# Will this change to a Trainium2 kernel pass its check?

The kernel runs 3 model parts in a row (switch, bloom560, glmedge) on the 8 cores of one Trainium2 chip. It is written with Tile and Bass and kept as a source tree under src/, which a build step joins into one file. The check builds it, runs it in the instruction-level simulator with the race detector on, and compares the outputs with a reference. The source before the change passes.

## The change

~~~diff
--- a/src/bloom560/attention.py
+++ b/src/bloom560/attention.py
@@ -38,20 +38,18 @@
         return spread(self.k.a.mix2[64 * (g % 2) : 64 * (g % 2) + 64, :, 64 * (g // 2) : 64 * (g // 2) + 64], i, n, turned)
 def attention(k):
     one, two = Projection(k, 0, (1, 0, 5, 7)), Projection(k, 1, (1, 3, 3, 3))
-    first, second = range(3), range(3, 6)
-    one.project(K)
-    one.take(K)
-    one.project(Q)
-    one.take(Q)
-    one.project(V, first)
+    for m in (K, Q, V):
+        one.project(m, 0)
+    for m in (K, Q, V):
+        one.project(m, 1)
+        one.take(m)
     Attention(k, (one, two)).run({
-        (1, "score"): lambda: (one.project(V, second), one.take(V)),
-        (2, "score"): lambda: two.project(K, first), (2, "turn"): one.turn,
-        (3, "score"): lambda: (two.project(K, second), two.take(K)),
-        (3, "mix"): lambda: two.project(Q, first, one.ticks[Q]),
-        (4, "turn"): lambda: two.project(Q, second), (5, "score"): lambda: two.take(Q),
-        (5, "turn"): lambda: two.project(V, first, two.ticks[K]),
-        (6, "turn"): lambda: two.project(V, second), (7, "score"): lambda: two.take(V),
+        (1, "turn"): one.turn, (2, "score"): lambda: two.project(K, 0),
+        (3, "score"): lambda: (two.project(K, 1), two.take(K)),
+        (3, "mix"): lambda: two.project(Q, 0, one.ticks[Q]),
+        (4, "turn"): lambda: two.project(Q, 1), (5, "score"): lambda: two.take(Q),
+        (5, "turn"): lambda: two.project(V, 0, two.ticks[K]),
+        (6, "turn"): lambda: two.project(V, 1), (7, "score"): lambda: two.take(V),
         (8, "score"): two.turn,
     })
 
--- a/src/bloom560/front.py
+++ b/src/bloom560/front.py
@@ -25,7 +25,7 @@
         for t in range(3):
             last = nc.tensor.transpose(zt[:, 128 * t : 128 * t + 128], a.z2[:, 3 * i + t :: KIN], a.ident[:])
         k.pe.wait(eng, k.pe(last))
-        out = a.z2t[:, :, 3 * i : 3 * i + 3, :].rearrange("p c k j -> p k c j")
-        counter(copy(out, zt.rearrange("p (k c j) -> p k c j", k=3, c=2)))
-    warm(k, 4, 12)
+        out = a.z2t[:, :, 3 * i : 3 * i + 3, :].rearrange("p b k j -> p k b j")
+        counter(copy(out, zt.rearrange("p (k b j) -> p k b j", k=3, b=4)))
+    warm(k, 4, 8)
 
--- a/src/bloom560/plan.py
+++ b/src/bloom560/plan.py
@@ -9,10 +9,10 @@
     **stack(W0 + 57_344, ("alibi2", [2, 1024], F32), end=WU2),
     **stack(
         A0,
-        ("y0b", [768], BF), ("z2", [768], BF), ("z2t", [2, 6, 64], BF), ("qa2", [1024], BF), ("qb2", [1024], BF), ("k2", [1024], BF),
+        ("y0b", [768], BF), ("z2", [768], BF), ("z2t", [4, 6, 32], BF), ("qa2", [1024], BF), ("qb2", [1024], BF), ("k2", [1024], BF),
         ("vt2", [1024], BF), ("v2", [8, 2, 65], BF), ("nat2", [4, 64], BF), end=A0 + 22_016,
     ),
-    **stack(A0 + 22_016, ("zall2_0", [8, 6, 64], BF), ("zall2_1", [8, 6, 64], BF), ("mix2", [8, 128], BF), ("got2", [8, 128], BF)),
+    **stack(A0 + 22_016, *((f"zall2_{b}", [8, 6, 32], BF) for b in range(4)), ("mix2", [8, 128], BF), ("got2", [8, 128], BF)),
     **stack(A0 + 4608, ("h3p", [8, 128], BF), ("pp_0", [512], BF), ("pp_1", [512], BF), ("pr_0", [512], BF), ("pr_1", [512], BF), end=A0 + 22_016),
     **stack(A0 + 22_016, ("hid2", [32, 128], BF), ("h3t", [8, 128], BF), ("z3", [1024], BF)),
     **stack(A0 + 38_944, ("y1b_0", [512], BF), ("y1b_1", [512], BF), ("brow2", [2, 1024], BF), end=A0 + 45_088),
--- a/src/bloom560/qkv.py
+++ b/src/bloom560/qkv.py
@@ -5,15 +5,15 @@
 class Projection:
     def __init__(self, k, c, banks):
         self.k, self.c, self.banks, self.ticks, self.projected = k, c, banks, {}, {}
-        self.z = (k.a.zall2_1 if c else k.a.zall2_0)[:]
-    def project(self, m, steps=range(KIN), free=()):
+        self.z = ((k.a.zall2_0, k.a.zall2_1), (k.a.zall2_2, k.a.zall2_3))[c]
+    def project(self, m, b, free=()):
         a, nc = self.k.a, self.k.nc
         for counter, tick in free:
             counter.wait(nc.tensor, tick)
-        bank, z = a.bank(self.banks[m]), self.z.rearrange("p r k (b j) -> p k b r j", b=2)
-        for t in steps:
-            last = nc.tensor.matmul(bank.rearrange("p (b r j) -> p b r j", b=2, r=8), a.wqkv2[:, t, m, :], z[:, t, :, :, :], start=t == 0, stop=t == KIN - 1)
-        if steps[-1] == KIN - 1:
+        out = a.bank(self.banks[m])[:, 256 * b : 256 * b + 256].rearrange("p (r j) -> p r j", r=8)
+        for t in range(KIN):
+            last = nc.tensor.matmul(out, a.wqkv2[:, t, m, :], self.z[b][:, :, t, :], start=t == 0, stop=t == KIN - 1)
+        if b:
             self.projected[m] = self.k.pe(last)
     def take(self, m):
         k, a, c, v, s = self.k, self.k.a, self.c, self.k.nc.vector, self.k.nc.scalar
--- a/src/bloom560/sections.py
+++ b/src/bloom560/sections.py
@@ -29,7 +29,7 @@
 def attend(k):
     with section(
         k, "bloom_attention",
-        pe="ps ident wqkv2 zall2_0 zall2_1 vt2 qa2 qb2 k2 p2 pt2 v2 nat2 zeros",
+        pe="ps ident wqkv2 zall2_0 zall2_1 zall2_2 zall2_3 vt2 qa2 qb2 k2 p2 pt2 v2 nat2 zeros",
         act="ps zeros bias2 qa2 vt2 v2 s2 negm2 p2 pt2 mix2",
         dve="ps bias2 qa2 qb2 k2 v2 alibi2 negm2 s2 pt2 rec2 nat2 mix2",
         pool="pick3 sum3",
@@ -37,7 +37,7 @@
         glm_front.constants(k)
         touch(k, pe="wqkv2", act="qa2 vt2 v2 p2", dve="k2 qb2 s2 mix2")
         prepare.pad(k)
-        warm(k, 3, 10)
+        warm(k, 3, 4)
         rest(k, "z2t")
         load.load_up(k, (3,))
         load.load_row_biases(k)
--- a/src/schedule.py
+++ b/src/schedule.py
@@ -19,8 +19,8 @@
         exchange(k, [(a.back_in[:], a.back[:])], rearrange=ROWS, sizes=dict(j=16))
         fallback(k, read_flag(k))
         bloom.begin(k)
-        halves = enumerate((a.zall2_0, a.zall2_1))
-        exchange(k, [(out[:].rearrange("p r k t -> p r (k t)"), a.z2t[:, c, :, :].rearrange("p k t -> p (k t)")) for c, out in halves], repeat="R p f -> S p R f")
+        quarters = enumerate((a.zall2_0, a.zall2_1, a.zall2_2, a.zall2_3))
+        exchange(k, [(out[:].rearrange("p r k t -> p r (k t)"), a.z2t[:, b, :, :].rearrange("p k t -> p (k t)")) for b, out in quarters], repeat="R p f -> S p R f")
         bloom.attend(k)
         y0.own()
         exchange(k, [(a.got2[:], a.mix2[:])], rearrange=HEADS)
~~~

## Review

The change splits the z exchange into four quarter tiles, reorders the first batch's projections and moves one.turn earlier. What does src/bloom560/attention.py hold before the change, and which banks and ticks does it use?

~~~text
$ cat -n src/bloom560/attention.py | sed -n '1,75p'
1	from src.bloom560.qkv import K, Q, TURNED, V, Projection
2	from src.common.softmax import Units, spread
3	class Attention(Units):
4	    order = [(0, range(0, 4)), (1, range(0, 4)), (0, range(4, 8)), (1, range(7, 3, -1))]
5	    units = [(h, i, 128 * i + 128) for h, tiles in order for i in tiles]
6	    on_dve = (1, 3, 5, 7, 9, 13)
7	    fill = range(10, 16)
8	    def __init__(self, k, projections):
9	        super().__init__(k)
10	        a, self.projections = k.a, projections
11	        self.key, self.values = a.k2, a.v2
12	        self.s, self.p, self.pt, self.nat, self.negm, self.rec, self.back = a.s2, a.p2, a.pt2, a.nat2, a.negm2, a.rec2, a.ident
13	    def wait_for(self, c, *what):
14	        for m in what:
15	            for counter, tick in self.projections[c].ticks[m]:
16	                counter.wait(self.k.nc.tensor, tick)
17	    def score(self, u):
18	        if u % 8 == 0:
19	            self.wait_for(u // 8, Q, K)
20	        if u == 9:
21	            self.wait_for(1, TURNED)
22	        super().score(u)
23	    def turn(self, u, *only):
24	        if u == 1:
25	            self.wait_for(0, V)
26	        super().turn(u, *only)
27	    def mix(self, u):
28	        if u % 8 == 0:
29	            self.wait_for(u // 8, TURNED)
30	        super().mix(u)
31	    def q(self, head, tile):
32	        return (self.k.a.qb2 if head else self.k.a.qa2)[:, 128 * tile : 128 * tile + 128]
33	    def bias(self, head, tile, n):
34	        return self.k.a.alibi2[:, head, 1024 - n : 1024]
35	    def weights(self, p, j):
36	        return p[:, 128 * j : 128 * j + 128]
37	    def sent(self, g, i, n, turned, on_act):
38	        return spread(self.k.a.mix2[64 * (g % 2) : 64 * (g % 2) + 64, :, 64 * (g // 2) : 64 * (g // 2) + 64], i, n, turned)
39	def attention(k):
40	    one, two = Projection(k, 0, (1, 0, 5, 7)), Projection(k, 1, (1, 3, 3, 3))
41	    first, second = range(3), range(3, 6)
42	    one.project(K)
43	    one.take(K)
44	    one.project(Q)
45	    one.take(Q)
46	    one.project(V, first)
47	    Attention(k, (one, two)).run({
48	        (1, "score"): lambda: (one.project(V, second), one.take(V)),
49	        (2, "score"): lambda: two.project(K, first), (2, "turn"): one.turn,
50	        (3, "score"): lambda: (two.project(K, second), two.take(K)),
51	        (3, "mix"): lambda: two.project(Q, first, one.ticks[Q]),
52	        (4, "turn"): lambda: two.project(Q, second), (5, "score"): lambda: two.take(Q),
53	        (5, "turn"): lambda: two.project(V, first, two.ticks[K]),
54	        (6, "turn"): lambda: two.project(V, second), (7, "score"): lambda: two.take(V),
55	        (8, "score"): two.turn,
56	    })
~~~

attention.py shows wait_for(0, V) before turn(1), first batch banks (1, 0, 5, 7), second (1, 3, 3, 3). Open hazards: the turn bank of one.turn against score, the V tick wait, and accumulation per half bank. What do project, take and turn in qkv.py do?

~~~text
$ cat -n src/bloom560/qkv.py | sed -n '1,70p'
1	from src.bloom560.config import KIN
2	from src.common.arena import BF
3	from src.common.kernel import ACTF, ALU
4	Q, K, V, TURNED = range(4)
5	class Projection:
6	    def __init__(self, k, c, banks):
7	        self.k, self.c, self.banks, self.ticks, self.projected = k, c, banks, {}, {}
8	        self.z = (k.a.zall2_1 if c else k.a.zall2_0)[:]
9	    def project(self, m, steps=range(KIN), free=()):
10	        a, nc = self.k.a, self.k.nc
11	        for counter, tick in free:
12	            counter.wait(nc.tensor, tick)
13	        bank, z = a.bank(self.banks[m]), self.z.rearrange("p r k (b j) -> p k b r j", b=2)
14	        for t in steps:
15	            last = nc.tensor.matmul(bank.rearrange("p (b r j) -> p b r j", b=2, r=8), a.wqkv2[:, t, m, :], z[:, t, :, :, :], start=t == 0, stop=t == KIN - 1)
16	        if steps[-1] == KIN - 1:
17	            self.projected[m] = self.k.pe(last)
18	    def take(self, m):
19	        k, a, c, v, s = self.k, self.k.a, self.c, self.k.nc.vector, self.k.nc.scalar
20	        cols, bank, head_a, head_b = slice(512 * c, 512 * c + 512), a.bank(self.banks[m]), slice(0, 64), slice(64, 128)
21	        if m == V:
22	            k.pe.wait(s, self.projected[V])
23	            self.ticks[V] = [(k.act, k.act(s.activation(a.vt2[:, cols], bank, ACTF.Identity, bias=a.bias2[:, 2:3])))]
24	            return
25	        k.pe.wait(v, self.projected[m])
26	        if m == K:
27	            self.ticks[K] = [(k.dve, k.dve(v.tensor_scalar(a.k2[:, cols], bank, a.bias2[:, 1:2], None, op0=ALU.add)))]
28	            return
29	        k.pe.wait(s, self.projected[Q])
30	        one = k.act(s.activation(a.qa2[head_a, cols], bank[head_a, :], ACTF.Identity, bias=a.bias2[head_a, 3:4], scale=0.125))
31	        two = k.dve(v.tensor_scalar(a.qb2[head_b, cols], bank[head_b, :], a.bias2[head_b, 0:1], 0.125, op0=ALU.add, op1=ALU.mult))
32	        self.ticks[Q] = [(k.act, one), (k.dve, two)]
33	    def turn(self):
34	        k, a, c, nc = self.k, self.k.a, self.c, self.k.nc
35	        for counter, tick in self.ticks[V]:
36	            counter.wait(nc.tensor, tick)
37	        vt = a.bank(self.banks[TURNED], dtype=BF)[:, 0:512]
38	        for i in range(4):
39	            last = nc.tensor.transpose(vt[:, 128 * i : 128 * i + 128], a.vt2[:, 512 * c + 128 * i : 512 * c + 128 * i + 128], a.ident[:])
40	        k.pe.wait(nc.scalar, k.pe(last))
41	        out = a.v2[:, 4 * c : 4 * c + 4, :, 0:64]
42	        self.ticks[TURNED] = [(k.act, k.act(nc.scalar.copy(out, vt.rearrange("p (i h e) -> p i h e", i=4, h=2))))]
~~~

The banks and waits of the attention order are known from attention.py, not yet the order of score, turn and mix with the hooks. Which banks do they use in src/common/softmax.py?

~~~text
$ cat -n src/common/softmax.py | sed -n '1,80p'
1	from src.common.arena import BF
2	from src.common.kernel import ACTF, ALU
3	from src.common.warm import warm
4	COLUMNS = (slice(0, 65), slice(65, 130))
5	def spread(half, i, n, turned):
6	    if n == 4:
7	        return [(half.rearrange("p s (b j) -> p b s j", b=2), turned.rearrange("p (b s j) -> p b s j", b=2, s=8))]
8	    pairs, at = [], 0
9	    while n:
10	        m, b, s = 2 - i % 2 if n > 1 else 1, i // 2, 4 * (i % 2)
11	        pairs.append((half[:, s : s + 4 * m, 32 * b : 32 * b + 32], turned[:, at : at + 128 * m].rearrange("p (s j) -> p s j", j=32)))
12	        i, n, at = i + m, n - m, at + 128 * m
13	    return pairs
14	class Units:
15	    key = values = s = p = pt = nat = negm = rec = back = None
16	    units = on_dve = ()
17	    fill = ()
18	    def __init__(self, k):
19	        self.k, self.t, self.last = k, {}, len(self.units) - 1
20	    def wait(self, engine, *key):
21	        counter, tick = self.t[key]
22	        counter.wait(engine, tick)
23	    def place(self, u):
24	        return self.units[u][1] % 4
25	    def mixed(self, u):
26	        return (6 + u // 4 % 2 if u < self.last else 7 - u // 4 % 2), self.place(u)
27	    def halves(self, u):
28	        n = self.units[u][2] // 128
29	        mid = (n + 1) // 2 if u == self.last else n
30	        return [(i, lo, hi, bank) for i, lo, hi, bank in ((0, 0, mid, 4 + u % 2), (1, mid, n, 0)) if lo < hi]
31	    def score(self, u):
32	        k, nc, (head, tile, n) = self.k, self.k.nc, self.units[u]
33	        if u >= 2:
34	            self.wait(nc.tensor, "max", u - 2)
35	        out = k.a.bank(2 * (u % 2), 2)
36	        if u in self.fill:
37	            warm(k, 2 * (u % 2), 1)
38	        for x in range(0, n, 512):
39	            last = nc.tensor.matmul(out[:, x : min(n, x + 512)], self.q(head, tile), self.key[:, x : min(n, x + 512)], start=True, stop=True)
40	        self.t["score", u] = k.pe, k.pe(last)
41	    def maximum(self, u):
42	        k, v, (head, tile, n) = self.k, self.k.nc.vector, self.units[u]
43	        self.wait(v, "score", u)
44	        if u >= 2:
45	            self.wait(v, "exp", u - 2, 0)
46	        self.t["max", u] = k.dve, k.dve(v.tensor_tensor_reduce(
47	            out=self.s[:, u % 2, 0:n], in0=k.a.bank(2 * (u % 2), 2)[:, 0:n], in1=self.bias(head, tile, n), scale=-1.0, scalar=3.0e38,
48	            op0=ALU.add, op1=ALU.min, accum_out=self.negm[:, u : u + 1],
49	        ))
50	    def exp(self, u):
51	        k, s = self.k, self.k.nc.scalar
52	        self.wait(s, "max", u)
53	        if u >= 2:
54	            self.wait(s, "turn", u - 2, 0)
55	        for i, lo, hi, _ in self.halves(u):
56	            x = slice(128 * lo, 128 * hi)
57	            self.t["exp", u, i] = k.act, k.act(s.activation(self.p[:, u % 2, x], self.s[:, u % 2, x], ACTF.Exp, bias=self.negm[:, u : u + 1], scale=-1.0))
58	    def turn(self, u, only=slice(None)):
59	        k, nc = self.k, self.k.nc
60	        for i, lo, hi, bank in self.halves(u)[only]:
61	            self.wait(nc.tensor, "exp", u, i)
62	            if u >= 2:
63	                self.wait(nc.tensor, *(("max", u - 1) if i else ("copy", u - 2, 0)))
64	            for j in range(lo, hi):
65	                last = nc.tensor.transpose(k.a.bank(bank, dtype=BF)[:, 128 * (j - lo) : 128 * (j - lo) + 128], self.weights(self.p[:, u % 2, :], j), k.a.ident[:])
66	            self.t["turn", u, i] = k.pe, k.pe(last)
67	    def copy(self, u):
68	        k, nc = self.k, self.k.nc
69	        on_dve = u in self.on_dve or u == self.last
70	        eng, c, copy = (nc.vector, k.dve, nc.vector.tensor_copy) if on_dve else (nc.scalar, k.act, nc.scalar.copy)
71	        for i, lo, hi, bank in self.halves(u):
72	            self.wait(eng, "turn", u, i)
73	            if u >= 2 and not i:
74	                self.wait(eng, "mix", u - 2)
75	            self.t["copy", u, i] = c, c(copy(self.pt[:, u % 2, 128 * lo : 128 * hi], k.a.bank(bank, dtype=BF)[:, 0 : 128 * (hi - lo)]))
76	    def mix(self, u):
77	        k, nc, (bank, place), taken = self.k, self.k.nc, self.mixed(u), COLUMNS[self.units[u][0]]
78	        if u % 4 == 0 and u >= 8:
79	            self.wait(nc.tensor, "sent", u - 8)
80	        if u == self.last:
~~~

score uses bank(2*(u%2), 2), turn uses 4 + u%2, mix waits for a TURNED tick at u = 0. The hook order was not in those lines. Where does run place the hooks relative to score, turn, mix?

~~~text
$ cat -n src/common/softmax.py | sed -n '76,150p'
76	    def mix(self, u):
77	        k, nc, (bank, place), taken = self.k, self.k.nc, self.mixed(u), COLUMNS[self.units[u][0]]
78	        if u % 4 == 0 and u >= 8:
79	            self.wait(nc.tensor, "sent", u - 8)
80	        if u == self.last:
81	            self.wait(nc.tensor, "sent", u - 7)
82	        out, v, n = k.a.bank(bank)[:, 128 * place : 128 * place + 65], self.values[:].rearrange("p j h e -> p j (h e)"), self.units[u][2] // 128
83	        for i, lo, hi, _ in self.halves(u):
84	            self.wait(nc.tensor, "copy", u, i)
85	            for j in range(lo, hi):
86	                last = nc.tensor.matmul(out, self.pt[:, u % 2, 128 * j : 128 * j + 128], v[:, j, taken], start=j == 0, stop=j == n - 1)
87	        self.t["mix", u] = k.pe, k.pe(last)
88	    def places(self, first, n):
89	        lo = min(self.mixed(u)[1] for u in range(first, first + n))
90	        return slice(lo, lo + n)
91	    def normalize(self, first, n):
92	        k, v, at = self.k, self.k.nc.vector, self.places(first, n)
93	        out = k.a.bank(self.mixed(first)[0]).rearrange("p (u e) -> p u e", u=4)[:, at, :]
94	        self.wait(v, "mix", first + n - 1)
95	        k.dve.wait(v, k.dve(v.reciprocal(self.rec[:, at], out[:, :, 64])))
96	        self.t["nat", first] = k.dve, k.dve(v.tensor_tensor(self.nat[:, at, :], out[:, :, 0:64], self.rec[:, at].unsqueeze(2).broadcast_to([128, n, 64]), op=ALU.mult))
97	    def send(self, first, n, on_act=False):
98	        k, nc, at, head = self.k, self.k.nc, self.places(first, n), self.units[first][0]
99	        self.wait(nc.tensor, "nat", first)
100	        turned = k.a.bank(self.mixed(first)[0], dtype=BF)[0:64, 0:512]
101	        for u in range(at.start, at.stop):
102	            last = nc.tensor.transpose(turned[:, 128 * u : 128 * u + 128], self.nat[:, u, :], self.back[:])
103	        eng, c = (nc.scalar, k.act) if on_act else (nc.vector, k.dve)
104	        k.pe.wait(eng, k.pe(last))
105	        for out, in_ in self.sent(first // 4, at.start, n, turned[:, 128 * at.start : 128 * at.stop], on_act):
106	            last = self.deliver(eng, head, out, in_, on_act)
107	        self.t["sent", first] = c, c(last)
108	    def deliver(self, eng, head, out, in_, on_act):
109	        return eng.copy(out, in_) if on_act else eng.tensor_copy(out, in_)
110	    def run(self, beside):
111	        n = self.last + 1
112	        for step in range(n):
113	            at = lambda place: beside[step, place]() if (step, place) in beside else None
114	            self.score(step)
115	            self.maximum(step)
116	            if step >= 1:
117	                self.exp(step - 1)
118	            at("score")
119	            if step >= 2:
120	                self.turn(step - 2)
121	                self.copy(step - 2)
122	            at("turn")
123	            if step >= 3:
124	                self.mix(step - 3)
125	            at("mix")
126	            if step % 4 == 2 and step >= 6:
127	                self.normalize(step - 6, 4)
128	            if step % 4 == 3 and step >= 7:
129	                self.send(step - 7, 4, on_act=step == n - 1)
130	        self.exp(n - 1)
131	        self.turn(n - 2)
132	        self.copy(n - 2)
133	        self.turn(n - 1, slice(0, 1))
134	        self.mix(n - 3)
135	        self.turn(n - 1, slice(1, 2))
136	        self.copy(n - 1)
137	        warm(self.k, 1, 1)
138	        self.mix(n - 2)
139	        self.normalize(n - 4, 3)
140	        self.mix(n - 1)
141	        self.send(n - 4, 3, on_act=True)
142	        self.normalize(n - 1, 1)
143	        self.send(n - 1, 1)
144	        warm(self.k, 1, 5)
~~~

The banks in softmax.py and qkv.py are read; the exchange is still unread. Which lines of src name zall2, z2t, exchange, rest, or touch?

~~~text
$ grep -rnE 'zall2|z2t|def exchange|def rest|def touch|def section|def warm|exchange\(' src
src/bloom560/sections.py:16:        act="ps zeros y0b mv2 z2t",
src/bloom560/sections.py:19:        touch(k, pe="comb", act="z2t", dve="y0b z2")
src/bloom560/sections.py:27:        finished(k, k.dve, "z2t")
src/bloom560/sections.py:32:        pe="ps ident wqkv2 zall2_0 zall2_1 vt2 qa2 qb2 k2 p2 pt2 v2 nat2 zeros",
src/bloom560/sections.py:41:        rest(k, "z2t")
src/bloom560/front.py:28:        out = a.z2t[:, :, 3 * i : 3 * i + 3, :].rearrange("p c k j -> p k c j")
src/bloom560/plan.py:12:        ("y0b", [768], BF), ("z2", [768], BF), ("z2t", [2, 6, 64], BF), ("qa2", [1024], BF), ("qb2", [1024], BF), ("k2", [1024], BF),
src/bloom560/plan.py:15:    **stack(A0 + 22_016, ("zall2_0", [8, 6, 64], BF), ("zall2_1", [8, 6, 64], BF), ("mix2", [8, 128], BF), ("got2", [8, 128], BF)),
src/bloom560/qkv.py:8:        self.z = (k.a.zall2_1 if c else k.a.zall2_0)[:]
src/schedule.py:15:        exchange(k, [(a.got1a[0:64], a.mix1a[0:64]), (a.got1b[64:128], a.mix1b[64:128])], rearrange=HEADS)
src/schedule.py:17:        exchange(k, [(a.sent_in[:], a.sent[:])], rearrange=ROWS, sizes=dict(j=16))
src/schedule.py:19:        exchange(k, [(a.back_in[:], a.back[:])], rearrange=ROWS, sizes=dict(j=16))
src/schedule.py:22:        halves = enumerate((a.zall2_0, a.zall2_1))
src/schedule.py:23:        exchange(k, [(out[:].rearrange("p r k t -> p r (k t)"), a.z2t[:, c, :, :].rearrange("p k t -> p (k t)")) for c, out in halves], repeat="R p f -> S p R f")
src/schedule.py:26:        exchange(k, [(a.got2[:], a.mix2[:])], rearrange=HEADS)
src/schedule.py:45:        exchange(k, parts, y1.moves(1), lambda: y1.store(1), last, y2.moves(), rearrange="R (S j) f -> S (R j) f", sizes=dict(j=16))
src/common/warm.py:2:def warm(k, bank, n):
src/common/warm.py:6:def touch(k, pe="", act="", dve="", bank=7, spare=6):
src/common/stream.py:28:def rest(k, name):
src/common/order.py:19:def section(k, name, **uses):
src/common/exchange.py:6:def exchange(k, parts, early=(), stored=None, then=None, moves=(), **pattern):
~~~

The hooks run after exp(step-1), after copy(step-2) and after mix(step-3), so one.turn at (1, "turn") precedes mix(0) at step 3. With Q, K, V = 0, 1, 2, batch two uses banks 1, 3, 3. Grep named the exchange file: how does it queue and signal four parts?

~~~text
$ cat -n src/common/exchange.py | sed -n '1,60p'
1	from contextlib import contextmanager
2	from concourse import mybir
3	from concourse.replica_groups import get_cc_xor_peer_info
4	from src.common.arena import BF
5	from src.common.kernel import CORES
6	def exchange(k, parts, early=(), stored=None, then=None, moves=(), **pattern):
7	    n, sent = len(parts), k.nc.gpsimd.remote_dma_broadcast_local_sem_inc * len(parts)
8	    outs = [out for out, _ in parts] + [every for _, every, _ in (*early, *moves)]
9	    with k.tc.collective(replica_groups=CORES, shared_outs=outs, sems=len(outs) + 1) as cc:
10	        local, sems = cc.sems[0], cc.sems[1:]
11	        if early:
12	            send_to_rank0(k, cc, early, sems[n:])
13	        if stored:
14	            on_rank0(k, stored)
15	        for (out, in_), sem in zip(parts, sems):
16	            inc = cc.remote_dma_broadcast_einops(out, in_, remote_sem=sem, local_sem=local, **pattern)
17	            cc.wait_inc(sem, inc, acquire=[out])
18	        if then:
19	            then()
20	            send_to_rank0(k, cc, moves, sems[n + len(early) :])
21	        cc.wait_inc(local, sent, acquire_for_writing=[in_ for _, in_ in parts], block_collective=True)
22	class Relay:
23	    def __init__(self, k, cc):
24	        self.k, self.cc, self.sems = k, cc, list(cc.sems)
25	    def take(self, n):
26	        taken, self.sems = self.sems[:n], self.sems[n:]
27	        return taken
28	    def swap(self, pairs, moves=()):
29	        cc, sems = self.cc, self.take(len(pairs) + len(moves))
30	        for arm in self.k.tc.SwitchCoreId([mybir.EngineType.Pool], n=128):
31	            peer, back = (get_cc_xor_peer_info(x, 1, node_id_4=arm.node_id_4) for x in (arm.logical, arm.logical ^ 1))
32	            for (out, in_), sem in zip(pairs, sems):
33	                cc.remote_dma(out, in_, remote_sem=sem, pid=peer.peer_pid, routing_id=peer.peer_routing_id, dma_engine_mask=peer.peer_dma_mask)
34	            for (out, _), sem in zip(pairs, sems):
35	                cc.wait_inc(sem, back.peer_dma_mask.bit_count(), acquire=[out])
36	            move(cc, arm, moves, sems[len(pairs) :])
37	    def gather(self, out, in_, **pattern):
38	        local, sem = self.take(2)
39	        self.cc.wait_inc(sem, self.cc.remote_dma_broadcast_einops(out, in_, remote_sem=sem, local_sem=local, **pattern), acquire=[out])
40	        self.cc.wait_inc(local, self.k.nc.gpsimd.remote_dma_broadcast_local_sem_inc, acquire_for_writing=[in_], block_collective=True)
41	    def move(self, moves):
42	        send_to_rank0(self.k, self.cc, moves, self.take(len(moves)))
43	@contextmanager
44	def relay(k, outs, gathers=1):
45	    with k.tc.collective(replica_groups=CORES, shared_outs=outs, sems=len(outs) + gathers, stream="swap") as cc:
46	        yield Relay(k, cc)
47	def on_rank0(k, work, *engines):
48	    for arm in k.tc.SwitchCoreId([mybir.EngineType.SP, *engines], n=128):
49	        if arm.logical % 8 == 0:
50	            work()
51	def send_to_rank0(k, cc, moves, sems):
52	    for arm in k.tc.SwitchCoreId([mybir.EngineType.Pool], n=128):
53	        move(cc, arm, moves, sems)
54	def move(cc, arm, moves, sems):
55	    rank = arm.logical % 8
56	    if rank:
57	        peer = get_cc_xor_peer_info(arm.logical, rank, node_id_4=arm.node_id_4)
58	        for (part, _, place), sem in zip(moves, sems):
59	            cc.remote_dma(place(rank), part, remote_sem=sem, pid=peer.peer_pid, routing_id=peer.peer_routing_id, dma_engine_mask=peer.peer_dma_mask)
60	    else:
~~~

plan.py line 15 places the zall2 tiles at A0 + 22_016; its neighbours are unread. Which tiles share those bytes?

~~~text
$ cat -n src/bloom560/plan.py | sed -n '1,60p'
1	from src.common.arena import A0, BF, F32, W0, WO2, WQ2, WU2, stack
2	PLAN = {
3	    **{f"wu2_{c}": (WU2 + at, [2, 2048], BF) for c, at in enumerate((0, 8192, 24_576, 32_768))},
4	    **{f"wd2_{c}": (at, [4, 1024], BF) for c, at in enumerate((WU2 + 40_960, WU2 + 49_152, W0, W0 + 8192))},
5	    **stack(WO2, ("wo2", [8, 1024], BF)),
6	    **stack(WQ2, ("wraw2", [3, 6, 128], BF), ("wqkv2", [6, 3, 128], BF), end=A0),
7	    **stack(WU2 + 16_384, ("wext2", [3, 6, 128], BF), end=WU2 + 21_504),
8	    **stack(W0 + 40_960, ("s2", [2, 1024], F32), ("p2", [2, 1024], BF), ("pt2", [2, 1024], BF), end=W0 + 57_344),
9	    **stack(W0 + 57_344, ("alibi2", [2, 1024], F32), end=WU2),
10	    **stack(
11	        A0,
12	        ("y0b", [768], BF), ("z2", [768], BF), ("z2t", [2, 6, 64], BF), ("qa2", [1024], BF), ("qb2", [1024], BF), ("k2", [1024], BF),
13	        ("vt2", [1024], BF), ("v2", [8, 2, 65], BF), ("nat2", [4, 64], BF), end=A0 + 22_016,
14	    ),
15	    **stack(A0 + 22_016, ("zall2_0", [8, 6, 64], BF), ("zall2_1", [8, 6, 64], BF), ("mix2", [8, 128], BF), ("got2", [8, 128], BF)),
16	    **stack(A0 + 4608, ("h3p", [8, 128], BF), ("pp_0", [512], BF), ("pp_1", [512], BF), ("pr_0", [512], BF), ("pr_1", [512], BF), end=A0 + 22_016),
17	    **stack(A0 + 22_016, ("hid2", [32, 128], BF), ("h3t", [8, 128], BF), ("z3", [1024], BF)),
18	    **stack(A0 + 38_944, ("y1b_0", [512], BF), ("y1b_1", [512], BF), ("brow2", [2, 1024], BF), end=A0 + 45_088),
19	    **stack(
20	        A0 + 47_136,
21	        ("colv", [70], F32), ("ba2", [6], BF), ("bx2", [6], BF), ("negm2", [16], F32), ("rec2", [8], F32), ("bias2", [4], F32), ("st2", [4, 6], F32), ("mv2", [2], F32), ("shift2", [1], F32), end=A0 + 48_160,
22	    ),
23	}
~~~

Four quarters of 8*6*32*2 = 3072 bytes fill the same 12288. The attention section also calls prepare.pad. What does pad in src/bloom560/prepare.py write, and on which engine?

~~~text
$ grep -rnE . src/bloom560/prepare.py
1:from src.bloom560.config import BIG, KIN
2:from src.common import columns
3:from src.common.arena import BF
4:from src.common.kernel import ACTF, ALU
5:def zero(k):
6:    a, g = k.a, k.nc.gpsimd
7:    return k.pool(g.memset(a.wext2[:, :, 4:6, :], 0.0))
8:def pad(k):
9:    a, v = k.a, k.nc.vector
10:    k.act.wait(v, k.act.n)
11:    v.memset(a.qa2[64:128, :], 0.0)
12:    v.memset(a.qb2[0:64, :], 0.0)
13:    k.dve(v.memset(a.v2[:, :, :, 64:65], 1.0))
14:def alongside(k):
15:    a, g, v, s, pool, dve, act = k.a, k.nc.gpsimd, k.nc.vector, k.nc.scalar, k.pool, k.dve, k.act
16:    ints = a.alibi2[:, 1, :].bitcast(a.counti.dtype)
17:    pool.wait(v, pool(g.iota(ints, pattern=[[1, 1024]], base=-896, channel_multiplier=-1)))
18:    dve.wait(v, dve(v.tensor_scalar_mul(a.alibi2[:, 0, :], ints, columns.slope(a, 0))))
19:    yield
20:    scaled = dve(v.tensor_scalar_mul(a.alibi2[:, 1, :], ints, columns.slope(a, 1)))
21:    yield
22:    dve.wait(g, scaled)
23:    for h in range(2):
24:        out = a.alibi2[:, h, :]
25:        last = g.affine_select(out=out, in_=out, pattern=[[-1, 1024]], compare_op=ALU.is_ge, fill=-BIG, base=896, channel_multiplier=1)
26:    pool(last)
27:    scaled = None
28:    for t in range(KIN + 1):
29:        if scaled is not None:
30:            act.wait(v, scaled)
31:            out = a.wqkv2[0:43, t - 1, :, :]
32:            dve(v.scalar_tensor_tensor(out, a.wext2[0:43, :, t - 1, :], columns.ext(a, "bloom560_g_a", t - 1), out, op0=ALU.mult, op1=ALU.add))
33:        if t < KIN:
34:            scaled = act(s.activation(a.wqkv2[:, t, :, :], a.wraw2[:, :, t, :], ACTF.Copy, scale=columns.six(a, "bloom560_g_a", t)))
35:        yield
36:def bias_sums(k):
37:    nc, a = k.nc, k.a
38:    columns.turn(k, a.bank(7))
39:    for m in range(3):
40:        out = a.bank(5)[:, m : m + 1]
(52 lines in all)
~~~

pad writes qa2, qb2 and v2 on nc.vector with a dve tick. The PSUM start rule is open: a half bank starts while the other half holds finished sums. How does the interpreter in lib treat start for regions of a bank?

~~~text
$ grep -rnE 'zero_region|pending_zero|pending zero|zero region|accumulat.*(bank|psum)|(start flag|start=True)' lib/concourse
(library or docs, not printed)
~~~

exchange asks for len(outs) + 1 semaphores, now 5 for the quarters. The five semaphores of this exchange are still to be compared with those of other exchanges. Which lines set PIECES, stack, ps, bank and the semaphores of the kernel?

~~~text
$ grep -rnE 'PIECES|def stack|def bank|alloc_semaphore|sems=|A0 ?=|"ps"' src
src/bloom560/sections.py:87:        finished(k, k.act, "ps", "hid2", "cols", "part2", "pq3")
src/bloom560/sections.py:106:        finished(k, k.dve, "pp_1", "ps")
src/bloom560/sections.py:117:        finished(k, k.dve, "y1b_0", "ps")
src/schedule.py:43:        parts = [(getattr(a, f"parts3_{n}")[:], getattr(a, f"part3_{n}")[:]) for n in range(len(glm_mlp.PIECES))]
src/common/arena.py:7:A0 = 158_208
src/common/arena.py:25:        self.ps = nc.alloc_psum_tensor("ps", [128, 4096], F32)
src/common/arena.py:31:    def bank(self, b, n=1, dtype=F32):
src/common/arena.py:34:def stack(base, *items, end=BYTES):
src/common/stream.py:5:        self.ring = [tc.alloc_semaphore(f"load{i}") for i in range(RING)]
src/common/order.py:4:        self.sem, self.engine, self.n = tc.alloc_semaphore(name), engine, 0
src/common/exchange.py:9:    with k.tc.collective(replica_groups=CORES, shared_outs=outs, sems=len(outs) + 1) as cc:
src/common/exchange.py:45:    with k.tc.collective(replica_groups=CORES, shared_outs=outs, sems=len(outs) + gathers, stream="swap") as cc:
src/common/kernel.py:13:        self.bunch = tc.alloc_semaphore("bunch")
src/glmedge/config.py:4:PIECES = (slice(0, 512), slice(512, 1024), slice(1024, 1536), slice(1536, 1792), slice(1792, 2048))
src/glmedge/sections.py:20:    with section(k, "glm_sum", pe="ps same16 parts3_0 parts3_1 parts3_2 parts3_3 parts3_4 pick3 y1b_0 y1b_1", act="ps", dve="ps"):
src/glmedge/mlp.py:5:from src.glmedge.config import FT, KT, PIECES
src/glmedge/mlp.py:55:    for n, cols in enumerate(PIECES):
src/glmedge/mlp.py:67:    return [(getattr(k.a, f"y2_{n}")[rows(n), :], cols) for n, cols in enumerate(PIECES)]
src/glmedge/mlp.py:69:    return k.a.bank(n % 2)[rows(n), 0 : PIECES[n].stop - PIECES[n].start]
src/glmedge/mlp.py:71:    cols, y1b = slice(PIECES[n].start % 1024, (PIECES[n].stop - 1) % 1024 + 1), (k.a.y1b_0, k.a.y1b_1)
src/glmedge/plan.py:2:from src.glmedge.config import PIECES
src/glmedge/plan.py:6:    **stack(A0 + 22_016, *((f"{name}_{n}", [p.stop - p.start], BF) for name in ("part3", "parts3") for n, p in enumerate(PIECES))),
src/glmedge/plan.py:10:    **stack(WU2 + 24_576, ("y2all", [2048], BF), *((f"y2_{n}", [p.stop - p.start], BF) for n, p in enumerate(PIECES))),
~~~

grep pointed to lib/concourse/kernels/einsum.py 599 for what start=True clears, which decides whether a second half of a bank wipes the first. What exactly do these lines state?

~~~text
$ cat -n lib/concourse/kernels/einsum.py | sed -n '592,612p'
(library or docs, not printed)
~~~

The comment at einsum.py 599 to 601 says that a matmul's start=True resets the has_written bits of the whole 2KB bank it lands in but leaves the data, so a finished half should survive. exchange.py 21 waits out the local count. The capacity of the send ring stays open but is likely harmless. Does the changed kernel pass?

## Verdict

1. The change splits z2t and zall2 into four blocks of 32 columns, projects by half bank, and moves one.take(V) and one.turn earlier.
2. Bytes: four tiles of 8*6*32*2 = 3072 equal two of 6144 (plan.py 15), so mix2 stays put. Block b at columns 256*b keeps the old (b r j) order of qkv.py 15.
3. PSUM: a half finishes before the other starts; start=True resets the bank's has_written bits, not its data (comment at einsum.py 599-601). take follows the second half's tick.
4. Batch one uses banks 1, 0, 5, 7 for Q, K, V, TURNED. score(0) waits for Q and K, turn(1) for V (attention.py 18-25). Bank 7 is next written by mix(4), after mix(0) waited for TURNED.
5. one.turn at step 1 follows take(V) and precedes mix(0) at step 3. In the run, ACT runs exp(0) first, which needs max(0) and score(0): no cycle. pad's v2 column is other bytes, and score waits for the later DVE tick.
6. Batch two keeps its steps: bank 1 waits for one.ticks[Q], bank 3 for two.ticks[K].
7. Exchange: one semaphore per quarter; the local count scales with len(parts) (exchange.py 7-21). All four tiles stand in the pe list.
8. Open, weighing most: the capacity of the send rings and rules on 384-byte pieces were not read. The last exchange sends five parts, so failure is unlikely.

Forecast: passes.

## The check

~~~text
tile_stack_switch_bloom560_glmedge.py: 40 modules, 1916 lines
Relative error of output 0 in the simulator: 4.141e-03
Relative error of output 1 in the simulator: 6.897e-03
Relative error of output 2 in the simulator: 7.866e-03
1 passed
~~~

## What the pass rests on

The check passed, so the open point on send rings and 384-byte pieces did not fail it, though their limits remain unread. Safety likely rests on the tick of the second half. Which lines of qkv.py now set and await projected?

~~~text
$ grep -rnE 'if b:|projected|def project|start=' src/bloom560/qkv.py
7:        self.k, self.c, self.banks, self.ticks, self.projected = k, c, banks, {}, {}
9:    def project(self, m, b, free=()):
15:            last = nc.tensor.matmul(out, a.wqkv2[:, t, m, :], self.z[b][:, :, t, :], start=t == 0, stop=t == KIN - 1)
16:        if b:
17:            self.projected[m] = self.k.pe(last)
22:            k.pe.wait(s, self.projected[V])
25:        k.pe.wait(v, self.projected[m])
29:        k.pe.wait(s, self.projected[Q])
~~~

Line 17, under the condition of line 16, records the tick after the second half, and lines 22, 25 and 29 wait for it before the bank is read. If the tick is recorded after the first half instead, does the race detector report the read of the second half?

Lines 16 and 17 of qkv.py give projected[m] the PE tick of the second half, so that take reads a whole bank of 512 columns only when columns 256 to 511 are written. With the condition turned round, the tick belongs to the first half. The counts stay positive and each wait can be met, but in project(K, 1) followed by take(K) the DVE read of bank 0 is ordered only behind the matmuls of zall2_0. Nothing then orders it with the PE writes of the second half: a data race.

~~~diff
--- a/src/bloom560/qkv.py
+++ b/src/bloom560/qkv.py
@@ -13,7 +13,7 @@
         out = a.bank(self.banks[m])[:, 256 * b : 256 * b + 256].rearrange("p (r j) -> p r j", r=8)
         for t in range(KIN):
             last = nc.tensor.matmul(out, a.wqkv2[:, t, m, :], self.z[b][:, :, t, :], start=t == 0, stop=t == KIN - 1)
-        if b:
+        if not b:
             self.projected[m] = self.k.pe(last)
     def take(self, m):
         k, a, c, v, s = self.k, self.k.a, self.c, self.k.nc.vector, self.k.nc.scalar
~~~

The build should succeed, and the simulator should stop with a data race (RaceCondition) on PSUM tensor ps between a PE matmul of qkv.py line 15 and a take read in qkv.py, likely the K read on DVE at line 27.

~~~text
tile_stack_switch_bloom560_glmedge.py: 40 modules, 1916 lines
E   concourse.bass_interp.WorkerRaceCondition: Worker process crashed during simulation: 1 (exit code 1), 2 (exit code 1), 3 (exit code 1), 5 (exit code 1), 6 (exit code 1), 8 (exit code 1)
E   Worker 1 raised bass_rust.PsumBankConflict: PSUM bank conflict (core 0): PE WRITE(ps) and the earlier DVE READ(ps) both use PSUM bank 0, partitions 0-31, and nothing orders them: the earlier instruction is DVE instruction #163 and engine PE is only synchronized with DVE instructions through #154. Two engines may not access one 2048-byte PSUM bank within the same 32-partition quadrant at the same time, reads included and whether or not their bytes overlap (here partitions 0-127 on DVE and 0-127 on PE): the bank is one single-ported RAM per partition and the hardware does not arbitrate. On trn2 the NEFF runs to completion and NRT reports TRAINIUM_NC_ERROR_TYPE_PSUM_COLLISION (NRT_EXEC_COMPLETED_WITH_ERR, code 1004), a colliding read can return corrupted data and a colliding Activation or DVE write is mostly dropped; measured for every pairing of a PE write, an Activation read or write and a DVE read or write in one block, clean across quadrants and across banks. Order the two with a semaphore wait, or put them on different banks. (neuron-cc's scheduler fences such pairs, in a pass 
E   Prior Instruction I-1977 : DVE TensorScalarPtr wait:S[pe]>=93 out=[dt.bfloat16@timed_kernel/k2_200_set:[[1024, 128], [1, 512]]] in=[dt.float32@ps_set:[[4096, 128], [1, 512]], dt.float32@timed_kernel/bias2_226_set+1:[[4, 128], [1, 1]]] op0=AluOpType.add reverse0=False op1=AluOpType.bypass reverse1=False apply_transpose=False is_tensor_scalar_addr=False is_scalar_tensor_tensor=False is_tensor_tensor_scan=False negate_second_output=False  update:S[dve]++1 layer=timed_kernel
E   Current Instruction I-1970 :  PE Matmult wait:S[DMAHW2_88]>=16 out=[dt.float32@ps_set+256:[[4096, 128], [1, 256]]] in=[dt.bfloat16@timed_kernel/zall2_1_205_set:[[1536, 128], [192, 8], [1, 32]], dt.bfloat16@timed_kernel/wqkv2_189_set+128:[[2304, 128], [1, 128]]] start_tensor_calc=True stop_tensor_calc=False tile_size=(128, 128) tile_position=(0, 0)  layer=timed_kernel
E   Prior READ AP: PhysicalAccessPattern(ap=[[4096, 128], [1, 512]], offset=0, dtype=dt.float32, dynamic_ap_info=None, memref='ps', memsetref='ps_set', shape_register=None, bass_ap=None)
E   Current WRITE AP: PhysicalAccessPattern(ap=[[4096, 128], [1, 256]], offset=256, dtype=dt.float32, dynamic_ap_info=None, memref='ps', memsetref='ps_set', shape_register=None, bass_ap=None)
E   Prior Instruction Traceback:
E     File "test_sim_stack_switch_bloom560_glmedge.py", line 1161, in test_tile_stack_switch_bloom560_glmedge
E       _rtest()
E     File "test_sim_stack_switch_bloom560_glmedge.py", line 867, in test_tile_stack_switch_bloom560_glmedge
E       _ret = tile_stack_switch_bloom560_glmedge_kernel(tc, ins, outs)
E     File "src/main.py:32, in tile_stack_switch_bloom560_glmedge_kernel
E       schedule__run(k)
E     File "src/schedule.py:24, in schedule__run
E       bloom560_sections__attend(k)
E     File "src/bloom560/sections.py:45, in bloom560_sections__attend
E       bloom560_attention__attention(k)
E     File "src/bloom560/attention.py:45, in bloom560_attention__attention
E       one.take(m)
E     File "src/bloom560/qkv.py:27, in take
E       self.ticks[bloom560_qkv__K] = [(k.dve, k.dve(v.tensor_scalar(a.k2[:, cols], bank, a.bias2[:, 1:2], None, op0=common_kernel__ALU.add)))]
E   Current Instruction Traceback:
E     File "test_sim_stack_switch_bloom560_glmedge.py", line 1161, in test_tile_stack_switch_bloom560_glmedge
E       _rtest()
E     File "test_sim_stack_switch_bloom560_glmedge.py", line 867, in test_tile_stack_switch_bloom560_glmedge
E       _ret = tile_stack_switch_bloom560_glmedge_kernel(tc, ins, outs)
E     File "src/main.py:32, in tile_stack_switch_bloom560_glmedge_kernel
E       schedule__run(k)
E     File "src/schedule.py:24, in schedule__run
E       bloom560_sections__attend(k)
E     File "src/bloom560/sections.py:45, in bloom560_sections__attend
E       bloom560_attention__attention(k)
E     File "src/bloom560/attention.py:44, in bloom560_attention__attention
E       one.project(m, 1)
E     File "src/bloom560/qkv.py:15, in project
E       last = nc.tensor.matmul(out, a.wqkv2[:, t, m, :], self.z[b][:, :, t, :], start=t == 0, stop=t == bloom560_config__KIN - 1)
E   (The other workers' errors are in this exception's `raised`, and on stderr.)
1 failed
~~~

## Why

In src/bloom560/qkv.py the changed project fills a PSUM bank in two halves and records projected[m] only when b is nonzero, so the PE tick follows the second half's last matmul; take waits for it before reading the bank. The changed kernel passed. With "if not b" the run failed: DVE's K read at line 27 and PE's matmul from zall2_1, writing from column 256, used bank 0 with nothing ordering them. This bears out the choice of tick; the four-part exchange and the earlier one.turn were not isolated.

The probe's forecast slipped at the error's name: it expected RaceCondition, but worker 1 raised PsumBankConflict, on the pair of accesses it had named.

In these runs take held when its tick followed the bank's last projection matmul, and failed when the tick came before the second half.

Read before the verdict: src/bloom560/attention.py:1-75, src/bloom560/qkv.py:1-70, src/common/softmax.py:1-80, src/common/softmax.py:76-150, src/common/exchange.py:1-60, src/bloom560/plan.py:1-60, lib/concourse/kernels/einsum.py:592-612.
